# Will this change to a Trainium2 kernel pass its check?

The kernel runs 3 model parts in a row (nomic, lumina, bloom560) on the 8 cores of one Trainium2 chip. It is written with Tile and Bass and kept as a source tree under src/, which a build step joins into one file. The check builds it, runs it in the instruction-level simulator with the race detector on, and compares the outputs with a reference. The source before the change passes.

## The change

~~~diff
--- a/src/common/attention.py
+++ b/src/common/attention.py
@@ -1,15 +1,15 @@
 from src.common import pe
 from src.common.arena import Buffer
+from src.common.order import spread
 from src.common.small import columns
 from src.common.types import ACT, ALU, AX, BF, F32, P
 E = 64
 A = E + 1
 def shared(heads, keys, queries, last):
-    return [Buffer(f"att.{n}", [P, w], BF, 0, last, copies=heads) for n, w in (("kT", keys), ("qT", queries), ("qA", queries))]
-def clear(env, heads):
+    return [Buffer(f"att.{n}", [P, heads, w], BF, 0, last) for n, w in (("kT", keys), ("qT", queries), ("qA", queries))]
+def clear(env):
     for n in ("kT", "qT", "qA"):
-        for h in range(heads):
-            env.nc.gpsimd.memset(env.arena.one(f"att.{n}", h)[64:P, :], 0.0)
+        env.nc.gpsimd.memset(env.sb("att." + n)[64:P], 0.0)
 def buffers(pre, nt, nr, heads, first, last):
     return [
         Buffer(pre + "kv", [P, nr, 2 * heads, A], BF, first, last),
@@ -20,29 +20,31 @@
     def __init__(self, env, pre, nt, nr, heads, roles, mix, group):
         self.env, self.pre, self.nt, self.nr, self.heads, self.roles, self.mix, self.group = env, pre, nt, nr, heads, roles, mix, group
         self.kv, self.qn = env.sb(pre + "kv"), env.sb(pre + "qn")
-        self.kT, self.qT, self.qA = ([env.arena.one("att." + n, h)[:, 0:w] for h in range(heads)] for n, w in (("kT", nr * P), ("qT", nt * P), ("qA", nt * P)))
-        self.pt = {}
+        self.kT, self.qT, self.qA = (env.sb("att." + n)[:, :, 0:w] for n, w in (("kT", nr * P), ("qT", nt * P), ("qA", nt * P)))
+        self.pt, self.pv = {}, None
         env.nc.gpsimd.memset(self.kv[:, :, :, E:A], 1.0)
-    def flip(self, out, blocks, engine, role="tr0"):
-        rows = blocks[0].shape[1]
-        t = self.env.ps(self.roles[role], [rows, len(blocks), P], BF, self.pre + "tr")
-        for i, b in enumerate(blocks):
-            pe.transpose(self.env, t[:, i, :], b)
-        pe.copy(self.env, engine, out, t[:].rearrange("a n p -> a (n p)"))
-    def flip_keys(self, i, n):
-        for h in range(self.heads):
-            self.flip(self.kT[h][0:A, i * P : (i + n) * P], [self.kv[:, j, h, :] for j in range(i, i + n)], "act")
-    def flip_queries(self, i, n):
-        for h in range(self.heads):
-            self.flip(self.qT[h][0:E, i * P : (i + n) * P], [self.qn[:, j, h, 0:E] for j in range(i, i + n)], "dve")
+    def flip(self, out, source, i, n, height, engine):
+        t = self.env.ps(self.roles["tr0"], [height, n, self.heads, P], BF, self.pre + "tr")
+        for j in range(n):
+            for h in range(self.heads):
+                pe.transpose(self.env, t[:, j, h, :], source[:, i + j, h, 0:height])
+        to = out[0:height, :, i * P : (i + n) * P].rearrange("a h (j p) -> a j h p", p=P)
+        pe.copy(self.env, engine, to, t[:])
+    def flip_keys(self, i, n, engine="act"):
+        self.flip(self.kT, self.kv[:, :, 0 : self.heads, :], i, n, A, engine)
+    def flip_queries(self, i, n, engine="dve"):
+        self.flip(self.qT, self.qn, i, n, E, engine)
     def flip_shifted(self, h):
-        self.flip(self.qA[h][0:A, :], [self.qn[:, j, h, :] for j in range(self.nt)], "dve", "tr")
-    def row_max(self, h, t):
+        t = self.env.ps(self.roles["tr"], [A, self.nt, P], BF, self.pre + "tr")
+        for j in range(self.nt):
+            pe.transpose(self.env, t[:, j, :], self.qn[:, j, h, :])
+        pe.copy(self.env, "dve", self.qA[0:A, h, :], t[:].rearrange("a n p -> a (n p)"))
+    def row_max(self, h, t, role):
         env, r = self.env, self.nr * P
-        s = env.ps(self.roles["s"], [P, r], F32, self.pre + "s")
+        s = env.ps(self.roles[role], [P, r], F32, self.pre + "s")
         for j in range(0, r, 512):
             n = min(512, r - j)
-            env.nc.tensor.matmul(s[:, j : j + n], lhsT=self.qT[h][:, t * P : (t + 1) * P], rhs=self.kT[h][:, j : j + n], start=True, stop=True)
+            env.nc.tensor.matmul(s[:, j : j + n], lhsT=self.qT[:, h, t * P : (t + 1) * P], rhs=self.kT[:, h, j : j + n], start=True, stop=True)
         env.nc.vector.reduce_max(out=self.qn[:, t, h, E:A], in_=s[:], axis=AX.X, negate=True)
     def weights(self, h, r):
         env, n = self.env, self.nt * P // 2
@@ -50,30 +52,36 @@
             self.pt[h] = env.arena.next(self.pre + "PT")
         st = env.ps(self.roles["st"], [P, 2, 512], F32, self.pre + "st")
         for j in range(2):
-            env.nc.tensor.matmul(st[:, j, 0:n], lhsT=self.kT[h][:, r * P : (r + 1) * P], rhs=self.qA[h][:, j * n : (j + 1) * n], start=True, stop=True)
+            rhs = self.qA[:, h, j * n : (j + 1) * n]
+            env.nc.tensor.matmul(st[:, j, 0:n], lhsT=self.kT[:, h, r * P : (r + 1) * P], rhs=rhs, start=True, stop=True)
         env.nc.scalar.activation(out=self.pt[h][:, r, :].rearrange("p (j n) -> p j n", j=2), in_=st[:, :, 0:n], func=ACT.Exp, scale=0.125)
-    def values(self, h):
-        env, nc = self.env, self.env.nc
-        for t0 in range(0, self.nt, self.group):
-            n = min(self.group, self.nt - t0)
-            pv = env.ps(self.roles["pv"], [P, n, A], F32, self.pre + "pv")
-            for t in range(n):
-                at = (t0 + t) * P
-                pe.accumulate(env, pv[:, t, :], [(self.pt[h][:, r, at : at + P], self.kv[:, r, self.heads + h, :]) for r in range(self.nr)])
+    def value(self, h, t):
+        env, nc, t0 = self.env, self.env.nc, t - t % self.group
+        n = min(self.group, self.nt - t0)
+        if t == t0:
+            self.pv = env.ps(self.roles["pv"], [P, n, A], F32, self.pre + "pv")
+        pv = self.pv
+        pairs = [(self.pt[h][:, r, t * P : (t + 1) * P], self.kv[:, r, self.heads + h, :]) for r in range(self.nr)]
+        pe.accumulate(env, pv[:, t - t0, :], pairs)
+        if t - t0 == n - 1:
             inv = columns(env)[:, 0:n]
             nc.vector.reciprocal(inv, pv[:, :, E])
-            nc.vector.tensor_tensor(
-                out=self.mix[:, t0 : t0 + n, h * E : (h + 1) * E], in0=pv[:, :, 0:E], in1=inv.unsqueeze(2).to_broadcast([P, n, E]), op=ALU.mult
-            )
-    def run(self, beside):
+            out = self.mix[:, t0 : t0 + n, h * E : (h + 1) * E]
+            nc.vector.tensor_tensor(out=out, in0=pv[:, :, 0:E], in1=inv.unsqueeze(2).to_broadcast([P, n, E]), op=ALU.mult)
+    def run(self, beside=lambda h: None):
         for t in range(self.nt):
-            self.row_max(0, t)
+            self.row_max(0, t, "s0")
+        self.flip_shifted(0)
         for h in range(self.heads):
-            self.flip_shifted(h)
+            values = [(self.value, h - 1, t) for t in range(self.nt)] if h else []
+            tops = [(self.row_max, h + 1, t, "s") for t in range(self.nt)] if h + 1 < self.heads else []
             for r in range(self.nr):
                 self.weights(h, r)
-                if h + 1 < self.heads and r * self.nt // self.nr != (r - 1) * self.nt // self.nr:
-                    self.row_max(h + 1, r * self.nt // self.nr)
-            self.values(h)
+                spread(tops, self.nr - r - 1)
+                spread(values, self.nr - r - 2)
+            if h + 1 < self.heads:
+                self.flip_shifted(h + 1)
             beside(h)
+        for t in range(self.nt):
+            self.value(self.heads - 1, t)
 
--- a/src/common/consts.py
+++ b/src/common/consts.py
@@ -1,13 +1,13 @@
 from concourse.masks import make_identity
 from src.common.arena import Buffer
-from src.common.types import BF, F32, P
+from src.common.types import BF, P
 def buffers(last):
-    return [Buffer("c.ident", [P, P], BF, 0, last), Buffer("c.ones", [P, P], BF, 0, last), Buffer("c.onesf", [P, 1], F32, 0, last)]
+    return [Buffer("c.ident", [P, P], BF, 0, last), Buffer("c.ones", [P, P], BF, 0, last), Buffer("c.wide", [P, 512], BF, 0, last)]
 class Consts:
     def __init__(self, env):
         nc = env.nc
-        self.ident, self.ones, self.onesf = env.sb("c.ident"), env.sb("c.ones"), env.sb("c.onesf")
+        self.ident, self.ones, self.wide = env.sb("c.ident"), env.sb("c.ones"), env.sb("c.wide")
+        nc.vector.memset(self.ones[:], 1.0)
+        nc.vector.memset(self.wide[:], 1.0)
         make_identity(nc, self.ident[:])
-        nc.vector.memset(self.ones[:], 1.0)
-        nc.vector.memset(self.onesf[:], 1.0)
 
--- /dev/null
+++ b/src/common/order.py
@@ -0,0 +1,6 @@
+def spread(calls, steps):
+    n = -(-len(calls) // (steps + 1)) if steps >= 0 else len(calls)
+    for _ in range(n):
+        f, *args = calls.pop(0)
+        f(*args)
+
--- a/src/common/pe.py
+++ b/src/common/pe.py
@@ -1,4 +1,4 @@
-from src.common.types import ACT
+from src.common.types import ACT, F32
 def transpose(env, out, in_):
     n = in_.shape[0]
     env.nc.tensor.transpose(out, in_, env.consts.ident[0:n, 0:n])
@@ -13,4 +13,8 @@
         env.nc.vector.tensor_copy(out, in_)
     else:
         env.nc.gpsimd.tensor_copy(out, in_)
+def warm(env, role, n, tag):
+    t = env.ps(role, [128, 512], F32, tag)
+    for _ in range(n):
+        env.nc.tensor.matmul(t[:], lhsT=env.consts.ones[:], rhs=env.consts.wide[:], start=True, stop=True)
 
--- a/src/lumina/plan.py
+++ b/src/lumina/plan.py
@@ -6,7 +6,7 @@
 from src.lumina.config import BLOCK, D, HEADS, HIDDEN, KC, KZ, NR, NT
 MOD, BIAS, WIDE = (7, 1, 1), (6, 2, 1), (6, 1, 1)
 QKV, TR0 = (0, 2, 2), (6, 1, 2)
-ATT = {"s": (0, 2, 1), "st": (2, 2, 2), "pv": (6, 1, 1), "tr": (7, 1, 1), "tr0": TR0}
+ATT = {"s0": (0, 2, 3), "s": (0, 2, 1), "st": (2, 2, 2), "pv": (6, 1, 1), "tr": (7, 1, 1), "tr0": TR0}
 MIXT = (6, 1, 2)
 PROJ, ROWT = (0, 3, 1), (3, 1, 2)
 GATE, UP, HIDT, DOWN = (0, 1, 2), (2, 1, 2), (4, 1, 1), (5, 3, 1)
@@ -28,8 +28,8 @@
         Buffer("l.cc", [P, NR, 2, 64], BF, N_FFN, L_QKV),
         Buffer("l.ss", [P, NR, 2, 64], BF, N_FFN, L_QKV),
         Buffer("l.z", [P, 8, KZ, P], BF, N_OUT, L_QKV),
-        Buffer("l.raw", [P, 4, 2, HEADS, 64], BF, L_QKV, L_QKV, copies=2),
-        Buffer("l.sq", [P, 4, 2, HEADS, 64], BF, L_QKV, L_QKV, copies=2),
+        Buffer("l.raw", [P, 2, 2, HEADS, 64], BF, L_QKV, L_QKV, copies=3),
+        Buffer("l.sq", [P, 2, 2, HEADS, 64], BF, L_QKV, L_QKV, copies=3),
         Buffer("l.rope", [P, 2, HEADS, 64], BF, L_QKV, L_QKV, copies=4),
         Buffer("l.mix", [P, NT, HEADS * 64], BF, L_ATT, L_MIX),
         Buffer("l.send", [P, 8, 2, P], BF, L_ATT, L_MIX),
--- a/src/lumina/qkv.py
+++ b/src/lumina/qkv.py
@@ -5,7 +5,7 @@
 from src.lumina import plan
 from src.lumina.config import EPS, HEADS, KZ, NR
 from src.lumina.fold import KQ, W
-GROUP = 4
+GROUP = 2
 def project(env, att, i, raw, sq):
     z, w, row = env.sb("l.z"), env.sb("l.wf"), env.sb("l.brow")
     ps = env.ps(plan.QKV, [P, 2, 512], F32, "l.qkv")
@@ -16,25 +16,30 @@
     pe.copy(env, "act", raw, kq)
     env.nc.scalar.activation(out=sq, in_=kq, func=ACT.Square)
     pe.copy(env, "act", att.kv[:, i, HEADS:, 0:64], ps[:, 1, 0 : W - KQ].rearrange("p (h e) -> p h e", e=64))
-def turn(env, att, i, raw, sq):
+def scales(env, raw, sq):
     v, n, s = env.nc.vector, GROUP * 2 * HEADS, columns(env)
     var, rstd, tmp = s[:, 0:n], columns(env)[:, 0:n], s[:, n : 2 * n]
     v.reduce_sum(out=var, in_=sq.rearrange("p i a h e -> p (i a h) e"), axis=AX.X)
     v.tensor_scalar(out=var, in0=var, scalar1=1.0 / 64, scalar2=EPS, op0=ALU.mult, op1=ALU.add)
     rsqrt(env, var, rstd, tmp)
-    for j in range(GROUP):
-        a, b = (env.arena.next("l.rope")[:] for _ in range(2))
-        x = raw[:, j]
-        rope.turn(v, x, x, env.sb("l.cc")[:, i + j], env.sb("l.ss")[:, i + j], a, b)
-        for which, out in enumerate((att.kv[:, i + j, 0:HEADS, 0:64], att.qn[:, i + j, :, 0:64])):
-            at = (2 * j + which) * HEADS
-            v.tensor_tensor(out=out, in0=x[:, which], in1=rstd[:, at : at + HEADS].unsqueeze(2).to_broadcast([P, HEADS, 64]), op=ALU.mult)
+    return rstd
+def turn(env, att, i, j, raw, rstd):
+    v, x = env.nc.vector, raw[:, j]
+    a, b = (env.arena.next("l.rope")[:] for _ in range(2))
+    rope.turn(v, x, x, env.sb("l.cc")[:, i + j], env.sb("l.ss")[:, i + j], a, b)
+    for which, out in enumerate((att.kv[:, i + j, 0:HEADS, 0:64], att.qn[:, i + j, :, 0:64])):
+        at = (2 * j + which) * HEADS
+        v.tensor_tensor(out=out, in0=x[:, which], in1=rstd[:, at : at + HEADS].unsqueeze(2).to_broadcast([P, HEADS, 64]), op=ALU.mult)
 def run(env, att):
-    for i in range(0, NR, GROUP):
-        raw, sq = env.arena.next("l.raw"), env.arena.next("l.sq")
-        for j in range(GROUP):
-            project(env, att, i + j, raw[:, j], sq[:, j])
-        turn(env, att, i, raw[:], sq[:])
-        att.flip_keys(i, GROUP)
-        att.flip_queries(i, GROUP)
+    for i in range(0, NR + GROUP, GROUP):
+        if i < NR:
+            raw, sq = env.arena.next("l.raw"), env.arena.next("l.sq")
+            for j in range(GROUP):
+                project(env, att, i + j, raw[:, j], sq[:, j])
+            rstd = scales(env, raw[:], sq[:])
+            for j in range(GROUP):
+                turn(env, att, i, j, raw[:], rstd)
+        if i:
+            att.flip_queries(i - GROUP, GROUP)
+            att.flip_keys(i - GROUP, GROUP)
 
--- a/src/nomic/load.py
+++ b/src/nomic/load.py
@@ -15,7 +15,7 @@
 def start(env):
     nc, ins, w, xin = env.nc, env.ins, env.sb("n.wqkv"), env.sb("n.xin")
     for i, name in enumerate(("k", "v", "q")):
-        nc.sync.dma_start(out=w[:, :, i * 192 : (i + 1) * 192], in_=ins[f"nomic_w_{name}"].rearrange("(k p) c -> p k c", p=P))
+        nc.scalar.dma_start(out=w[:, :, i * 192 : (i + 1) * 192], in_=ins[f"nomic_w_{name}"].rearrange("(k p) c -> p k c", p=P))
     blocks = row_blocks(env)
     for at, n, row in blocks:
         nc.sync.dma_start(out=xin[:, at : at + n, :], in_=ins["nomic_x"][row(n * P), :].rearrange("(i p) c -> p i c", p=P))
--- a/src/nomic/plan.py
+++ b/src/nomic/plan.py
@@ -4,8 +4,8 @@
 from src.common.stream import Load
 from src.common.types import BF, F32, P
 from src.nomic.config import BLOCK, D, EXTRA, GROUPS, HEADS, HIDDEN, KC, MAIN, NR, NT, ROWS
-QKV, XT, TR0 = (0, 2, 2), (4, 1, 2), (6, 1, 2)
-ATT = {"s": (0, 3, 1), "st": (3, 2, 2), "pv": (7, 1, 1), "tr": (7, 1, 1), "tr0": TR0}
+QKV, XT, TR0, WARM = (0, 2, 2), (4, 1, 2), (6, 1, 2), (7, 1, 1)
+ATT = {"s0": (0, 3, 2), "s": (0, 3, 1), "st": (3, 2, 2), "pv": (7, 1, 1), "tr": (7, 1, 1), "tr0": TR0}
 MIXT = (5, 1, 2)
 PROJ_MAIN, PROJ_EXTRA, ROWT, SHARE = (0, 2, 1), (2, 1, 1), (4, 1, 1), (3, 1, 1)
 GATE, UP, DOWN_MAIN, DOWN_EXTRA = (0, 1, 2), (2, 1, 2), (4, 2, 1), (6, 1, 1)
--- a/src/nomic/qkv.py
+++ b/src/nomic/qkv.py
@@ -8,23 +8,28 @@
     kv, q = ps[:, 0, 0:384], ps[:, 1, 0:192]
     xt = [xT[:, k, i * P : (i + 1) * P] for k in range(KC)]
     pe.accumulate(env, kv, [(xt[k], w[:, k, 0:384]) for k in range(KC)])
-    pe.copy(env, "act", att.kv[:, i, :, 0:64], kv.rearrange("p (h e) -> p h e", e=64))
-    cc, ss = env.sb("n.cc")[:, i : i + 1, :], env.sb("n.ss")[:, i : i + 1, :]
-    turned = [att.kv[:, i, 0:HEADS, 0:64]]
     if i < NT:
         pe.accumulate(env, q, [(xt[k], w[:, k, 384:576]) for k in range(KC)])
+    pe.copy(env, "act", att.kv[:, i, :, 0:64], kv.rearrange("p (h e) -> p h e", e=64))
+    if i < NT:
         pe.copy(env, "act", att.qn[:, i, :, 0:64], q.rearrange("p (h e) -> p h e", e=64))
-        turned.append(att.qn[:, i, :, 0:64])
-    for x in turned:
-        a, b = (env.arena.next("n.rope")[:].unsqueeze(1) for _ in range(2))
-        x = x.unsqueeze(1)
-        rope.turn(nc.vector, x, x, cc, ss, a, b)
+def turn(env, att, i):
+    cc, ss = env.sb("n.cc")[:, i : i + 1, :], env.sb("n.ss")[:, i : i + 1, :]
+    for x in (att.kv[:, i, 0:HEADS, 0:64], att.qn[:, i, :, 0:64] if i < NT else None):
+        if x is not None:
+            a, b = (env.arena.next("n.rope")[:].unsqueeze(1) for _ in range(2))
+            rope.turn(env.nc.vector, x.unsqueeze(1), x.unsqueeze(1), cc, ss, a, b)
 def run(env, att):
-    for i in range(NR):
-        load.flip_x(env, i)
-        tile(env, att, i)
-        if i == NT - 1:
-            att.flip_queries(0, NT)
-            att.flip_keys(0, NT)
-    att.flip_keys(NT, NR - NT)
+    load.flip_x(env, 0)
+    for i in range(NR + 2):
+        if i + 1 < NR:
+            load.flip_x(env, i + 1)
+        if i < NR:
+            tile(env, att, i)
+            turn(env, att, i)
+        j = i - 2
+        if 0 <= j < NT:
+            att.flip_queries(j, 1)
+        if j >= 0 and j % 2:
+            att.flip_keys(j - 1, 2)
 
--- a/src/schedule.py
+++ b/src/schedule.py
@@ -1,10 +1,11 @@
 from contextlib import ExitStack
+from concourse import mybir
 from src.bloom560 import attend as battend
 from src.bloom560 import cache
 from src.bloom560 import ffn as bffn
 from src.bloom560 import plan as bplan
 from src.bloom560 import qkv as bqkv
-from src.common import attention, consts, segments, small
+from src.common import attention, consts, pe, segments, small
 from src.common.arena import Arena, Buffer
 from src.common.consts import Consts
 from src.common.exchange import Exchange
@@ -27,6 +28,7 @@
 from src.nomic import qkv as nqkv
 from src.nomic.config import HEADS, NR, NT
 LIMIT = 206 * 1024
+BY_HAND = {mybir.EngineType.PE, mybir.EngineType.DVE, mybir.EngineType.Activation}
 RING = 96 * 1024
 def run(env):
     with ExitStack() as stack:
@@ -35,22 +37,24 @@
         env.arena = Arena(stack, env.tc, buffers, LIMIT)
         env.pid = env.nc.partition_id()
         env.consts = Consts(env)
+        attention.clear(env)
         env.exchange = Exchange(env)
         ins = env.ins
+        att = attention.Attention(env, "n.", NT, NR, HEADS, nplan.ATT, env.sb("n.mix"), NT)
         nload.start(env)
         segments.start(env)
-        attention.clear(env, HEADS)
         modulate.start(env)
         nload.start_rows(env)
         fold.tables_start(env)
         loads = lplan.early_loads(ins) + nplan.loads(ins) + lplan.loads(ins, bplan.cache_loads(ins)) + bplan.loads(ins)
         env.stream = Stream(env, loads, "ring")
         env.stream.pump()
-        nomic(env)
-        lumina(env)
-        bloom(env)
-def nomic(env):
-    att = attention.Attention(env, "n.", NT, NR, HEADS, nplan.ATT, env.sb("n.mix"), NT)
+        with env.tc.manual_schedule(engines=BY_HAND):
+            nomic(env, att)
+            lumina(env)
+            bloom(env)
+def nomic(env, att):
+    pe.warm(env, nplan.WARM, 12, "n.warm")
     nqkv.run(env, att)
     att.run(lambda h: modulate.own_part(env) if h == 0 else None)
     nmix.send(env)
~~~

## Review

No result is in hand yet. The change moves attention buffers and load queues. How does src/schedule.py order the phases, and in which order are buffers and constants created before the change?

~~~text
$ cat -n src/schedule.py | sed -n '1,80p'
1	from contextlib import ExitStack
2	from src.bloom560 import attend as battend
3	from src.bloom560 import cache
4	from src.bloom560 import ffn as bffn
5	from src.bloom560 import plan as bplan
6	from src.bloom560 import qkv as bqkv
7	from src.common import attention, consts, segments, small
8	from src.common.arena import Arena, Buffer
9	from src.common.consts import Consts
10	from src.common.exchange import Exchange
11	from src.common.stages import L_ATT, LAST
12	from src.common.stream import Stream
13	from src.common.types import BF, P
14	from src.lumina import config as lconfig
15	from src.lumina import ffn as lffn
16	from src.lumina import finish as lfinish
17	from src.lumina import fold, modulate
18	from src.lumina import mix as lmix
19	from src.lumina import plan as lplan
20	from src.lumina import qkv as lqkv
21	from src.nomic import config as nconfig
22	from src.nomic import ffn as nffn
23	from src.nomic import finish as nfinish
24	from src.nomic import load as nload
25	from src.nomic import mix as nmix
26	from src.nomic import plan as nplan
27	from src.nomic import qkv as nqkv
28	from src.nomic.config import HEADS, NR, NT
29	LIMIT = 206 * 1024
30	RING = 96 * 1024
31	def run(env):
32	    with ExitStack() as stack:
33	        buffers = consts.buffers(LAST) + small.buffers(LAST) + segments.buffers(LAST) + attention.shared(HEADS, nconfig.ROWS, lconfig.ROWS, L_ATT) + [Buffer("ring", [P, RING // 2], BF, 0, LAST)]
34	        buffers += nplan.buffers() + lplan.buffers(LAST) + bplan.buffers()
35	        env.arena = Arena(stack, env.tc, buffers, LIMIT)
36	        env.pid = env.nc.partition_id()
37	        env.consts = Consts(env)
38	        env.exchange = Exchange(env)
39	        ins = env.ins
40	        nload.start(env)
41	        segments.start(env)
42	        attention.clear(env, HEADS)
43	        modulate.start(env)
44	        nload.start_rows(env)
45	        fold.tables_start(env)
46	        loads = lplan.early_loads(ins) + nplan.loads(ins) + lplan.loads(ins, bplan.cache_loads(ins)) + bplan.loads(ins)
47	        env.stream = Stream(env, loads, "ring")
48	        env.stream.pump()
49	        nomic(env)
50	        lumina(env)
51	        bloom(env)
52	def nomic(env):
53	    att = attention.Attention(env, "n.", NT, NR, HEADS, nplan.ATT, env.sb("n.mix"), NT)
54	    nqkv.run(env, att)
55	    att.run(lambda h: modulate.own_part(env) if h == 0 else None)
56	    nmix.send(env)
57	    nmix.project(env)
58	    nffn.up(env, lambda b: beside_nomic(env, b))
59	    nfinish.norm(env, *nffn.down(env))
60	    nfinish.hand_over(env, lconfig.EPS, env.sb("l.z"))
61	    nfinish.store(env)
62	def beside_nomic(env, b):
63	    if b == 0:
64	        fold.bias(env)
65	        fold.tables(env)
66	    elif b < 7:
67	        fold.weights(env, b - 1)
68	    else:
69	        for m in range(2, 6):
70	            modulate.widen(env, m)
71	def lumina(env):
72	    att = attention.Attention(env, "l.", lconfig.NT, lconfig.NR, lconfig.HEADS, lplan.ATT, env.sb("l.mix"), 4)
73	    lqkv.run(env, att)
74	    att.run(lambda h: None)
75	    lmix.send(env)
76	    lmix.project(env)
77	    cache.start(env)
78	    lfinish.finish(env, lffn.run(env, lambda b: beside_lumina(env, b)))
79	    bqkv.send_tokens(env, env.sb("l.y"))
80	    lfinish.store(env)
~~~

How does src/common/arena.py place SBUF buffers, their copies and their lifetimes?

~~~text
$ cat -n src/common/arena.py | sed -n '1,80p'
1	from src.common.types import BANK, size_of
2	ALIGN = 64
3	class Buffer:
4	    def __init__(self, name, shape, dtype, first, last, copies=1):
5	        self.name, self.shape, self.dtype, self.first, self.last, self.copies = name, list(shape), dtype, first, last, copies
6	        self.size = -(-size_of(shape, dtype) // ALIGN) * ALIGN
7	        self.offset = None
8	    @property
9	    def total(self):
10	        return self.size * self.copies
11	    def overlaps(self, other):
12	        return self.first <= other.last and other.first <= self.last
13	def pack(buffers, limit):
14	    placed, top = [], 0
15	    for b in sorted(buffers, key=lambda b: (-b.total, b.first)):
16	        at = 0
17	        for p in sorted((p for p in placed if p.overlaps(b)), key=lambda p: p.offset):
18	            if at + b.total <= p.offset:
19	                break
20	            at = max(at, p.offset + p.total)
21	        b.offset = at
22	        placed.append(b)
23	        top = max(top, at + b.total)
24	    assert top <= limit, f"SBUF plan needs {top} bytes of {limit}"
25	    return top
26	class Arena:
27	    def __init__(self, stack, tc, buffers, limit):
28	        self.used = pack(buffers, limit)
29	        self.plan = {b.name: b for b in buffers}
30	        assert len(self.plan) == len(buffers), "two buffers have one name"
31	        self.sbuf = stack.enter_context(tc.sbuf_pool(name="arena", bufs=1))
32	        self.psum = stack.enter_context(tc.psum_pool(name="banks", bufs=1))
33	        self.turn, self.kept, self.serial = {}, {}, 0
34	    def fresh(self, name, copy=0, shape=None, dtype=None):
35	        b = self.plan[name]
36	        self.serial += 1
37	        return self.sbuf.tile(shape or b.shape, dtype or b.dtype, name=f"{name.replace('.', '_')}_{self.serial}", offset=b.offset + copy * b.size)
38	    def one(self, name, copy=0):
39	        if (name, copy) not in self.kept:
40	            self.kept[name, copy] = self.fresh(name, copy)
41	        return self.kept[name, copy]
42	    def next(self, name):
43	        i = self.turn.get(name, 0)
44	        self.turn[name] = (i + 1) % self.plan[name].copies
45	        return self.fresh(name, i)
46	    def bytes_at(self, name, offset, shape, dtype):
47	        b = self.plan[name]
48	        assert offset + size_of(shape, dtype) <= b.total, (name, offset, shape)
49	        self.serial += 1
50	        return self.sbuf.tile(shape, dtype, name=f"{name.replace('.', '_')}_{self.serial}", offset=b.offset + offset)
51	    def bank(self, role, shape, dtype, tag):
52	        first, banks, tiles = role
53	        i = self.turn.get(role, 0)
54	        self.turn[role] = (i + 1) % tiles
55	        assert size_of(shape, dtype) <= banks * BANK, (tag, shape)
56	        self.serial += 1
57	        return self.psum.tile(shape, dtype, name=f"{tag.replace('.', '_')}_{self.serial}", offset=(first + i * banks) * BANK)
~~~

Arena's pack sorts by total size, then first stage, and asserts the limit. Where do docs describe manual scheduling and its deadlocks?

~~~text
$ grep -rnE 'manual_schedule|program order|deadlock' docs
(library or docs, not printed)
~~~

Arena.bank rotates banks for each role tuple and Arena.next rotates copies. Which banks, buffers and stages does src/nomic/plan.py hold?

~~~text
$ cat -n src/nomic/plan.py | sed -n '1,58p'
1	from src.common import attention, segments
2	from src.common.arena import Buffer
3	from src.common.stages import L_MIX, L_QKV, N_ATT, N_FFN, N_LOAD, N_MIX, N_OUT, N_QKV
4	from src.common.stream import Load
5	from src.common.types import BF, F32, P
6	from src.nomic.config import BLOCK, D, EXTRA, GROUPS, HEADS, HIDDEN, KC, MAIN, NR, NT, ROWS
7	QKV, XT, TR0 = (0, 2, 2), (4, 1, 2), (6, 1, 2)
8	ATT = {"s": (0, 3, 1), "st": (3, 2, 2), "pv": (7, 1, 1), "tr": (7, 1, 1), "tr0": TR0}
9	MIXT = (5, 1, 2)
10	PROJ_MAIN, PROJ_EXTRA, ROWT, SHARE = (0, 2, 1), (2, 1, 1), (4, 1, 1), (3, 1, 1)
11	GATE, UP, DOWN_MAIN, DOWN_EXTRA = (0, 1, 2), (2, 1, 2), (4, 2, 1), (6, 1, 1)
12	ZT = (0, 1, 1)
13	def buffers():
14	    rows, seg = MAIN + EXTRA, [segments.HEIGHT, D // segments.PARTS]
15	    return attention.buffers("n.", NT, NR, HEADS, N_QKV, N_ATT) + [
16	        Buffer("n.xin", [P, NR, D], BF, N_LOAD, N_QKV),
17	        Buffer("n.xT", [P, KC, ROWS], BF, N_LOAD, N_QKV),
18	        Buffer("n.xmain", [P, D], BF, N_LOAD, N_MIX),
19	        Buffer("n.xextra", seg, BF, N_LOAD, N_MIX),
20	        Buffer("n.cc", [P, NR, 64], BF, N_LOAD, N_QKV),
21	        Buffer("n.ss", [P, NR, 64], BF, N_LOAD, N_QKV),
22	        Buffer("n.rope", [P, HEADS, 64], BF, N_QKV, N_QKV, copies=4),
23	        Buffer("n.wqkv", [P, KC, 3 * HEADS * 64], BF, N_LOAD, N_QKV),
24	        Buffer("n.mix", [P, NT, HEADS * 64], BF, N_ATT, N_MIX),
25	        Buffer("n.sendm", [P, 8, 2, 64], BF, N_ATT, N_MIX),
26	        Buffer("n.sendx", [P, 8, 2, 16], BF, N_ATT, N_MIX),
27	        Buffer("n.recvm", [P, 2, 8, 64], BF, N_LOAD, N_MIX),
28	        Buffer("n.recvx", [P, 2, 8, 16], BF, N_LOAD, N_MIX),
29	        Buffer("n.vec", [P, 4, D], BF, N_LOAD, N_OUT),
30	        Buffer("n.vecx", [seg[0], 4, seg[1]], BF, N_LOAD, N_OUT),
31	        Buffer("n.hm", [P, D], BF, N_MIX, N_OUT),
32	        Buffer("n.hx", seg, BF, N_MIX, N_OUT),
33	        Buffer("n.ln", [P, D], F32, N_MIX, N_OUT, copies=2),
34	        Buffer("n.lnx", seg, F32, N_MIX, N_OUT, copies=2),
35	        Buffer("n.hT", [P, KC, rows], BF, N_MIX, N_FFN),
36	        Buffer("n.hid", [P, HIDDEN // P, rows], BF, N_FFN, N_FFN),
37	        Buffer("n.th", [P, 3, rows], BF, N_FFN, N_FFN, copies=2),
38	        Buffer("n.tmp", [P, 3, rows], F32, N_FFN, N_FFN, copies=2),
39	        Buffer("n.ym", [P, D], BF, N_OUT, L_MIX),
40	        Buffer("n.yx", seg, BF, N_OUT, N_OUT),
41	        Buffer("n.z", [P, D], BF, N_OUT, N_OUT),
42	        Buffer("n.zT", [P, KC, P], BF, N_OUT, N_OUT),
43	        Buffer("n.allm", [P, 8, D], BF, N_OUT, L_QKV),
44	        Buffer("n.allx", [seg[0], 8, seg[1]], BF, N_OUT, L_QKV),
45	    ]
46	def chunks(w, row, n):
47	    return w[row : row + n * P, :].rearrange("(k p) c -> p k c", p=P)
48	def loads(ins):
49	    wo = ins["nomic_w_o"].rearrange("(g r) c -> r g c", r=HEADS * 64)
50	    out = [Load("n.wo", [P, 2 * GROUPS, D], BF, [(lambda t: t[:, 0:GROUPS, :], wo[0:P]), (lambda t: t[0:64, GROUPS:, :], wo[P:])])]
51	    for b in range(HIDDEN // BLOCK):
52	        parts = []
53	        for i, w in enumerate(("nomic_w_gate", "nomic_w_up")):
54	            parts.append((lambda t, i=i: t[:, i], chunks(ins[w], 0, KC)[:, :, b * BLOCK : (b + 1) * BLOCK]))
55	        out.append(Load(f"n.gu{b}", [P, 2, KC, BLOCK], BF, parts))
56	    for b in range(HIDDEN // 512):
57	        out.append(Load(f"n.down{b}", [P, 4, D], BF, [(lambda t: t[:], chunks(ins["nomic_w_down"], b * 512, 4))]))
58	    return out
~~~

Arena.bank takes a role as first bank, bank count and tile count. Which roles and buffers does src/lumina/plan.py hold, and in which stages?

~~~text
$ cat -n src/lumina/plan.py | sed -n '1,71p'
1	from src.common import attention
2	from src.common.arena import Buffer
3	from src.common.stages import L_ATT, L_FFN, L_MIX, L_OUT, L_QKV, N_FFN, N_LOAD, N_MIX, N_OUT
4	from src.common.stream import Load
5	from src.common.types import BF, F32, P
6	from src.lumina.config import BLOCK, D, HEADS, HIDDEN, KC, KZ, NR, NT
7	MOD, BIAS, WIDE = (7, 1, 1), (6, 2, 1), (6, 1, 1)
8	QKV, TR0 = (0, 2, 2), (6, 1, 2)
9	ATT = {"s": (0, 2, 1), "st": (2, 2, 2), "pv": (6, 1, 1), "tr": (7, 1, 1), "tr0": TR0}
10	MIXT = (6, 1, 2)
11	PROJ, ROWT = (0, 3, 1), (3, 1, 2)
12	GATE, UP, HIDT, DOWN = (0, 1, 2), (2, 1, 2), (4, 1, 1), (5, 3, 1)
13	def buffers(last):
14	    w = 3 * HEADS * 64
15	    return attention.buffers("l.", NT, NR, HEADS, L_QKV, L_ATT) + [
16	        Buffer("l.cond", [P, 64], BF, N_LOAD, N_MIX),
17	        Buffer("l.rows", [KC, 2, P], BF, N_LOAD, N_MIX),
18	        Buffer("l.mod", [P, 9], F32, N_LOAD, N_MIX),
19	        Buffer("l.modall", [P, 8, 9], F32, N_LOAD, L_QKV),
20	        Buffer("l.mod0", [P, KC], BF, N_FFN, L_QKV),
21	        Buffer("l.diag", [P, 4, P], BF, N_FFN, N_FFN, copies=2),
22	        Buffer("l.wide", [P, 4, D], BF, N_FFN, L_OUT),
23	        Buffer("l.wf", [P, KZ, w], BF, N_FFN, L_QKV),
24	        Buffer("l.brow", [1, w], BF, N_FFN, L_QKV),
25	        Buffer("l.fold", [P, w], BF, N_FFN, N_FFN, copies=2),
26	        Buffer("l.angles", [P, 2, NR, 32], BF, N_LOAD, N_FFN),
27	        Buffer("l.gains", [P, 2, 64], BF, N_LOAD, N_FFN),
28	        Buffer("l.cc", [P, NR, 2, 64], BF, N_FFN, L_QKV),
29	        Buffer("l.ss", [P, NR, 2, 64], BF, N_FFN, L_QKV),
30	        Buffer("l.z", [P, 8, KZ, P], BF, N_OUT, L_QKV),
31	        Buffer("l.raw", [P, 4, 2, HEADS, 64], BF, L_QKV, L_QKV, copies=2),
32	        Buffer("l.sq", [P, 4, 2, HEADS, 64], BF, L_QKV, L_QKV, copies=2),
33	        Buffer("l.rope", [P, 2, HEADS, 64], BF, L_QKV, L_QKV, copies=4),
34	        Buffer("l.mix", [P, NT, HEADS * 64], BF, L_ATT, L_MIX),
35	        Buffer("l.send", [P, 8, 2, P], BF, L_ATT, L_MIX),
36	        Buffer("l.recv", [P, 2, 8, P], BF, L_ATT, L_MIX),
37	        Buffer("l.x1", [P, D], F32, L_MIX, L_OUT),
38	        Buffer("l.h", [P, D], BF, L_MIX, L_MIX),
39	        Buffer("l.ln", [P, D], F32, L_MIX, L_OUT),
40	        Buffer("l.hT", [P, KC, P], BF, L_MIX, L_FFN),
41	        Buffer("l.hid", [P, HIDDEN], BF, L_FFN, L_FFN),
42	        Buffer("l.hidT", [P, HIDDEN // P, P], BF, L_FFN, L_FFN),
43	        Buffer("l.th", [P, BLOCK], BF, L_FFN, L_FFN, copies=2),
44	        Buffer("l.tmp", [P, BLOCK], F32, L_FFN, L_FFN, copies=2),
45	        Buffer("l.y", [P, D], BF, L_OUT, last),
46	        Buffer("l.all", [P, 8, D], BF, L_OUT, last),
47	    ]
48	def chunks(w, row, n):
49	    return w[row : row + n * P, :].rearrange("(k p) c -> p k c", p=P)
50	def early_loads(ins):
51	    mod = ins["lumina_w_mod"]
52	    out = [Load(f"l.wmod{i}", [P, 2, 9 * P], BF, [(lambda t: t[:], chunks(mod, 2 * i * P, 2))]) for i in range(KC // 2)]
53	    parts = []
54	    for i, n in enumerate(("k", "q", "v")):
55	        parts.append((lambda t, i=i: t[:, :, i * 192 : (i + 1) * 192], chunks(ins["lumina_w_" + n], 0, KC)))
56	    return out + [Load("l.wqkv", [P, KC, 3 * HEADS * 64], BF, parts)]
57	def loads(ins, between):
58	    wo = ins["lumina_w_o"].rearrange("(r q) c -> q r c", q=HEADS * 64)
59	    out = []
60	    for i in range(4):
61	        two = slice(2 * i, 2 * i + 2)
62	        out.append(Load(f"l.wo{i}", [P, 2, 2, D], BF, [(lambda t: t[:, 0], wo[0:P, two]), (lambda t: t[0:64, 1], wo[P:, two])]))
63	    n = HIDDEN // BLOCK
64	    for b in range(n + 1):
65	        if b < n:
66	            cols = slice(b * BLOCK, (b + 1) * BLOCK)
67	            out += [Load(f"l.{w}{b}", [P, KC, BLOCK], BF, [(lambda t: t[:], chunks(ins["lumina_w_" + w], 0, KC)[:, :, cols])]) for w in ("gate", "up")]
68	        if b > 0:
69	            out += between if b == 2 else []
70	            out.append(Load(f"l.down{b - 1}", [P, 4, D], BF, [(lambda t: t[:], chunks(ins["lumina_w_down"], (b - 1) * BLOCK, 4))]))
71	    return out
~~~

The docs name 02-tile.md lines 184 to 194. The plans show pv, tr and TR0 sharing banks 6 and 7. Which order and slot waits does a manual region keep?

~~~text
$ cat -n docs/trainium-docs/programming-models/02-tile.md | sed -n '150,228p'
(library or docs, not printed)
~~~

By 02-tile.md line 206, the compile of a manual region ends in a deadlock where an instruction needs a pool slot whose release comes only from an instruction written later on its own engine. Arena.next rotates copies. How many PT copies does the attention buffer list give, and what runs between weights and values?

~~~text
$ cat -n src/common/attention.py | sed -n '1,78p'
1	from src.common import pe
2	from src.common.arena import Buffer
3	from src.common.small import columns
4	from src.common.types import ACT, ALU, AX, BF, F32, P
5	E = 64
6	A = E + 1
7	def shared(heads, keys, queries, last):
8	    return [Buffer(f"att.{n}", [P, w], BF, 0, last, copies=heads) for n, w in (("kT", keys), ("qT", queries), ("qA", queries))]
9	def clear(env, heads):
10	    for n in ("kT", "qT", "qA"):
11	        for h in range(heads):
12	            env.nc.gpsimd.memset(env.arena.one(f"att.{n}", h)[64:P, :], 0.0)
13	def buffers(pre, nt, nr, heads, first, last):
14	    return [
15	        Buffer(pre + "kv", [P, nr, 2 * heads, A], BF, first, last),
16	        Buffer(pre + "qn", [P, nt, heads, A], BF, first, last),
17	        Buffer(pre + "PT", [P, nr, nt * P], BF, last, last, copies=2),
18	    ]
19	class Attention:
20	    def __init__(self, env, pre, nt, nr, heads, roles, mix, group):
21	        self.env, self.pre, self.nt, self.nr, self.heads, self.roles, self.mix, self.group = env, pre, nt, nr, heads, roles, mix, group
22	        self.kv, self.qn = env.sb(pre + "kv"), env.sb(pre + "qn")
23	        self.kT, self.qT, self.qA = ([env.arena.one("att." + n, h)[:, 0:w] for h in range(heads)] for n, w in (("kT", nr * P), ("qT", nt * P), ("qA", nt * P)))
24	        self.pt = {}
25	        env.nc.gpsimd.memset(self.kv[:, :, :, E:A], 1.0)
26	    def flip(self, out, blocks, engine, role="tr0"):
27	        rows = blocks[0].shape[1]
28	        t = self.env.ps(self.roles[role], [rows, len(blocks), P], BF, self.pre + "tr")
29	        for i, b in enumerate(blocks):
30	            pe.transpose(self.env, t[:, i, :], b)
31	        pe.copy(self.env, engine, out, t[:].rearrange("a n p -> a (n p)"))
32	    def flip_keys(self, i, n):
33	        for h in range(self.heads):
34	            self.flip(self.kT[h][0:A, i * P : (i + n) * P], [self.kv[:, j, h, :] for j in range(i, i + n)], "act")
35	    def flip_queries(self, i, n):
36	        for h in range(self.heads):
37	            self.flip(self.qT[h][0:E, i * P : (i + n) * P], [self.qn[:, j, h, 0:E] for j in range(i, i + n)], "dve")
38	    def flip_shifted(self, h):
39	        self.flip(self.qA[h][0:A, :], [self.qn[:, j, h, :] for j in range(self.nt)], "dve", "tr")
40	    def row_max(self, h, t):
41	        env, r = self.env, self.nr * P
42	        s = env.ps(self.roles["s"], [P, r], F32, self.pre + "s")
43	        for j in range(0, r, 512):
44	            n = min(512, r - j)
45	            env.nc.tensor.matmul(s[:, j : j + n], lhsT=self.qT[h][:, t * P : (t + 1) * P], rhs=self.kT[h][:, j : j + n], start=True, stop=True)
46	        env.nc.vector.reduce_max(out=self.qn[:, t, h, E:A], in_=s[:], axis=AX.X, negate=True)
47	    def weights(self, h, r):
48	        env, n = self.env, self.nt * P // 2
49	        if r == 0:
50	            self.pt[h] = env.arena.next(self.pre + "PT")
51	        st = env.ps(self.roles["st"], [P, 2, 512], F32, self.pre + "st")
52	        for j in range(2):
53	            env.nc.tensor.matmul(st[:, j, 0:n], lhsT=self.kT[h][:, r * P : (r + 1) * P], rhs=self.qA[h][:, j * n : (j + 1) * n], start=True, stop=True)
54	        env.nc.scalar.activation(out=self.pt[h][:, r, :].rearrange("p (j n) -> p j n", j=2), in_=st[:, :, 0:n], func=ACT.Exp, scale=0.125)
55	    def values(self, h):
56	        env, nc = self.env, self.env.nc
57	        for t0 in range(0, self.nt, self.group):
58	            n = min(self.group, self.nt - t0)
59	            pv = env.ps(self.roles["pv"], [P, n, A], F32, self.pre + "pv")
60	            for t in range(n):
61	                at = (t0 + t) * P
62	                pe.accumulate(env, pv[:, t, :], [(self.pt[h][:, r, at : at + P], self.kv[:, r, self.heads + h, :]) for r in range(self.nr)])
63	            inv = columns(env)[:, 0:n]
64	            nc.vector.reciprocal(inv, pv[:, :, E])
65	            nc.vector.tensor_tensor(
66	                out=self.mix[:, t0 : t0 + n, h * E : (h + 1) * E], in0=pv[:, :, 0:E], in1=inv.unsqueeze(2).to_broadcast([P, n, E]), op=ALU.mult
67	            )
68	    def run(self, beside):
69	        for t in range(self.nt):
70	            self.row_max(0, t)
71	        for h in range(self.heads):
72	            self.flip_shifted(h)
73	            for r in range(self.nr):
74	                self.weights(h, r)
75	                if h + 1 < self.heads and r * self.nt // self.nr != (r - 1) * self.nt // self.nr:
76	                    self.row_max(h + 1, r * self.nt // self.nr)
77	            self.values(h)
78	            beside(h)
~~~

Att.run needs two PT copies and line 17 lists two. The new code creates n.mix before nload.start. Where do docs state when a tile placed by offset ends?

~~~text
$ grep -rnE offset= docs/trainium-docs/programming-models/02-tile.md
(library or docs, not printed)
~~~

Doc 02-tile.md line 48 ties a slot to its first write, so the early n.mix handle claims nothing. The packing needs all buffers alive with the larger c.wide. Which sizes and stages does src/bloom560/plan.py hold?

~~~text
$ cat -n src/bloom560/plan.py | sed -n '1,61p'
1	from src.bloom560.config import B, C, HIDDEN, KC, PAST, ROWS, VECS
2	from src.common.arena import Buffer
3	from src.common.stages import B_ATT, B_FFN, B_MIX, B_OUT, B_QKV, L_FFN, L_MIX, L_OUT
4	from src.common.stream import Load
5	from src.common.types import BF, F32, P
6	VEC, KFLIP = (4, 1, 1), (4, 1, 1)
7	XT, SUM, QKV, SCORE, NEW, PT, PV, WIDE = (0, 1, 1), (1, 1, 2), (3, 1, 1), (4, 1, 1), (5, 1, 1), (6, 1, 1), (7, 1, 1), (5, 1, 1)
8	OUT, UP, DOWN, YT = (0, 1, 1), (3, 1, 1), (4, 1, 1), (5, 1, 1)
9	def buffers():
10	    wide = [P, KC, B]
11	    return [
12	        Buffer("b.k", [P, B, C, P], BF, L_MIX, L_FFN),
13	        Buffer("b.v", [P, B, C, P], BF, L_MIX, B_ATT),
14	        Buffer("b.kT", [P, B, C, P], BF, L_FFN, B_ATT),
15	        Buffer("b.rows", [VECS, P], BF, L_MIX, L_FFN),
16	        Buffer("b.vec", [P, VECS], F32, L_FFN, B_OUT),
17	        Buffer("b.slope", [ROWS, 1], BF, L_MIX, L_FFN),
18	        Buffer("b.dist", [ROWS, PAST], F32, L_FFN, L_FFN),
19	        Buffer("b.alibi", [ROWS, PAST], F32, L_FFN, B_ATT),
20	        Buffer("b.sel", [ROWS, P], BF, L_FFN, B_ATT),
21	        Buffer("b.stack", [ROWS, B], BF, L_FFN, B_ATT),
22	        Buffer("b.qz", [P, B, ROWS], BF, L_FFN, B_ATT),
23	        Buffer("b.pz", [P, ROWS], BF, L_FFN, B_ATT),
24	        Buffer("b.x0", wide, BF, L_OUT, L_OUT),
25	        Buffer("b.xall", [P, 8, KC * B], BF, L_OUT, B_MIX),
26	        Buffer("b.f32", wide, F32, B_QKV, B_OUT, copies=6),
27	        Buffer("b.x1", wide, F32, B_MIX, B_OUT),
28	        Buffer("b.sq", wide, BF, B_QKV, B_FFN, copies=2),
29	        Buffer("b.h", wide, BF, B_QKV, B_FFN),
30	        Buffer("b.qkv", [P, 3, B], F32, B_QKV, B_ATT),
31	        Buffer("b.s", [ROWS, PAST + 1], F32, B_ATT, B_ATT, copies=2),
32	        Buffer("b.p", [ROWS, PAST + 1], BF, B_ATT, B_ATT),
33	        Buffer("b.pT", [P, C, ROWS], BF, B_ATT, B_ATT),
34	        Buffer("b.d", [ROWS, B], BF, B_ATT, B_ATT),
35	        Buffer("b.mix", [P, B], BF, B_ATT, B_MIX),
36	        Buffer("b.mixall", [P, 8, B], BF, L_OUT, B_MIX),
37	        Buffer("b.hid", [P, HIDDEN // P, B], BF, B_FFN, B_FFN),
38	        Buffer("b.part", wide, F32, B_FFN, B_OUT),
39	        Buffer("b.parts", [P, 8, KC * B], F32, L_OUT, B_OUT),
40	        Buffer("b.y", wide, BF, B_OUT, B_OUT),
41	        Buffer("b.out", [B, KC, P], BF, B_OUT, B_OUT),
42	    ]
43	def rows_of(w):
44	    return w.rearrange("(k p) c -> p k c", p=P)
45	def cache_loads(ins):
46	    out = []
47	    for n in "kv":
48	        src = ins[f"bloom560_{n}_past"]
49	        parts = []
50	        for c in range(C):
51	            for h in range(2):
52	                s = src[:, h].rearrange("b (p c) e -> p b c e", c=C)[:, :, c]
53	                parts.append((lambda t, c=c, h=h: t[:, :, c, h * 64 : (h + 1) * 64], s))
54	        out.append(Load(f"b.{n}", [P, B, C, P], BF, parts, buffer=f"b.{n}"))
55	    return out
56	def loads(ins):
57	    parts = [(lambda t, i=i: t[:, :, i * P : (i + 1) * P], rows_of(ins[f"bloom560_w_{n}"])) for i, n in enumerate("qkv")]
58	    out = [Load("b.wqkv", [P, KC, 3 * P], BF, parts)]
59	    out += [Load(f"b.wo{i}", [P, 4, KC * P], BF, [(lambda t: t[:], rows_of(ins["bloom560_w_o"])[:, 4 * i : 4 * i + 4])]) for i in range(2)]
60	    out.append(Load("b.up", [P, KC, HIDDEN], BF, [(lambda t: t[:], rows_of(ins["bloom560_w_up"]))]))
61	    return out + [Load("b.down", [P, HIDDEN // P, KC * P], BF, [(lambda t: t[:], rows_of(ins["bloom560_w_down"]))])]
~~~

Packing needs numbers: what do the configs, stages and segments set?

~~~text
$ grep -rnE '^[A-Z][A-Za-z_, 0-9]* = |Buffer\("s|return \[Buffer' src
src/main.py:3:ALL = ("core_a", "core_b", "hbm")
src/bloom560/config.py:1:B, D, PAST, HEADS, HIDDEN, EPS = 16, 1024, 512, 2, 512, 1e-5
src/bloom560/config.py:2:KC = D // 128
src/bloom560/config.py:3:C = PAST // 128
src/bloom560/config.py:4:ROWS = B * HEADS
src/bloom560/config.py:5:G_A, B_A, B_O, G_M, B_M, B_DOWN, B_Q, B_K, B_V, B_UP, VECS = 0, 8, 16, 24, 32, 40, 48, 49, 50, 51, 55
src/bloom560/plan.py:6:VEC, KFLIP = (4, 1, 1), (4, 1, 1)
src/bloom560/plan.py:7:XT, SUM, QKV, SCORE, NEW, PT, PV, WIDE = (0, 1, 1), (1, 1, 2), (3, 1, 1), (4, 1, 1), (5, 1, 1), (6, 1, 1), (7, 1, 1), (5, 1, 1)
src/bloom560/plan.py:8:OUT, UP, DOWN, YT = (0, 1, 1), (3, 1, 1), (4, 1, 1), (5, 1, 1)
src/bloom560/ffn.py:7:CUBE, ROOT = 0.044715, 0.7978845608028654
src/bloom560/cache.py:6:ROW_VECS = ("g_a", "b_a", "b_o", "g_m", "b_m", "b_down", "b_q", "b_k", "b_v", "b_up")
src/schedule.py:29:LIMIT = 206 * 1024
src/schedule.py:30:RING = 96 * 1024
src/common/stages.py:1:N_LOAD, N_QKV, N_ATT, N_MIX, N_FFN, N_OUT, L_QKV, L_ATT, L_MIX, L_FFN, L_OUT, B_QKV, B_ATT, B_MIX, B_FFN, B_OUT = range(16)
src/common/stages.py:2:LAST = B_OUT
src/common/arena.py:2:ALIGN = 64
src/common/small.py:3:WIDTH = 48
src/common/small.py:5:    return [Buffer("c.small", [P, WIDTH], F32, 0, last, copies=12)]
src/common/consts.py:5:    return [Buffer("c.ident", [P, P], BF, 0, last), Buffer("c.ones", [P, P], BF, 0, last), Buffer("c.onesf", [P, 1], F32, 0, last)]
src/common/attention.py:5:E = 64
src/common/attention.py:6:A = E + 1
src/common/attention.py:8:    return [Buffer(f"att.{n}", [P, w], BF, 0, last, copies=heads) for n, w in (("kT", keys), ("qT", queries), ("qA", queries))]
src/common/types.py:2:P = 128
src/common/types.py:3:CORES = 8
src/common/types.py:4:BF = mybir.dt.bfloat16
src/common/types.py:5:F32 = mybir.dt.float32
src/common/types.py:6:ACT = mybir.ActivationFunctionType
src/common/types.py:7:ALU = mybir.AluOpType
src/common/types.py:8:AX = mybir.AxisListType
src/common/types.py:9:BANK = 2048
src/common/types.py:10:EVERYONE = [list(range(CORES))]
src/common/rsqrt.py:3:GUESS = 0x5F3759DF
src/common/segments.py:3:ROWS, PARTS = 32, 3
src/common/segments.py:4:HEIGHT = ROWS * PARTS
src/common/segments.py:6:    return [Buffer("c.share", [HEIGHT, HEIGHT], F32, 0, last)]
src/nomic/config.py:1:ROWS, D, HIDDEN, EPS = 1280, 768, 3072, 1e-5
src/nomic/config.py:2:HEADS, GROUPS = 3, 4
src/nomic/config.py:3:MAIN, EXTRA = 128, 32
src/nomic/config.py:4:NT, NR = 5, 10
src/nomic/config.py:5:KC = D // 128
(69 lines in all)
~~~

Stages run from N_LOAD to B_OUT and c.small has 12 copies. The configs give nomic NT 5 and NR 10, so the pair flips at odd j cover rows 0 to 9. Does own_part interact with attention banks? What do start, own_part and widen in src/lumina/modulate.py run, and on which engines and tiles?

~~~text
$ cat -n src/lumina/modulate.py | sed -n '1,44p'
1	from src.common import pe
2	from src.common.types import ACT, ALU, BF, F32, P
3	from src.lumina import plan
4	from src.lumina.config import KC
5	def start(env):
6	    nc, rows = env.nc, env.sb("l.rows")
7	    nc.gpsimd.dma_start(out=rows[:, 0, :], in_=env.ins["lumina_cond"].rearrange("o (k p) -> (o k) p", p=P))
8	    nc.gpsimd.dma_start(out=rows[0:9, 1, :], in_=env.ins["lumina_b_mod"].rearrange("(k p) -> k p", p=P))
9	def own_part(env):
10	    nc, rows, c = env.nc, env.sb("l.rows"), env.sb("l.cond")
11	    t = env.ps(plan.MOD, [P, 2, KC], BF, "l.condt")
12	    pe.transpose(env, t[:, 0, :], rows[:, 0, :])
13	    pe.transpose(env, t[:, 1, 0:9], rows[0:9, 1, :])
14	    cond, bias, th, act = c[:, 0:12], c[:, 12:24], c[:, 24:36], c[:, 36:48]
15	    nc.vector.tensor_copy(cond, t[:, 0, :])
16	    nc.vector.tensor_copy(bias[:, 0:9], t[:, 1, 0:9])
17	    nc.scalar.activation(out=th, in_=cond, func=ACT.Tanh, scale=0.5)
18	    nc.vector.scalar_tensor_tensor(out=th, in0=th, scalar=1.0, in1=cond, op0=ALU.add, op1=ALU.mult)
19	    nc.vector.tensor_scalar(out=act, in0=th, scalar1=0.5, scalar2=None, op0=ALU.mult)
20	    ps = env.ps(plan.MOD, [P, 9], F32, "l.mod")
21	    for k in range(KC):
22	        w = env.stream.take(f"l.wmod{k // 2}")
23	        for b in range(9):
24	            first, last = k == 0 and b == 0, k == KC - 1
25	            nc.tensor.matmul(ps[:, b : b + 1], lhsT=w[:, k % 2, b * P : (b + 1) * P], rhs=act[:, k : k + 1], start=first, stop=last, skip_group_check=True)
26	        if k % 2:
27	            env.stream.done(f"l.wmod{k // 2}")
28	    mod = env.sb("l.mod")
29	    nc.vector.tensor_tensor(out=mod[:], in0=ps[:], in1=bias[:, 0:9], op=ALU.add)
30	    env.exchange.gather((env.sb("l.modall")[:], mod[:], "R p b -> S p R b"))
31	def column(env, m):
32	    return env.sb("l.modall")[:].rearrange("p r b -> p (r b)")[:, m * KC : (m + 1) * KC]
33	def widen(env, m):
34	    nc, wide, ident = env.nc, env.sb("l.wide"), env.consts.ident[:].unsqueeze(1).to_broadcast([P, 4, P])
35	    for j in range(0, KC, 4):
36	        d = env.arena.next("l.diag")
37	        nc.vector.tensor_tensor(out=d[:], in0=ident, in1=column(env, m)[:, j : j + 4].unsqueeze(2).to_broadcast([P, 4, P]), op=ALU.mult)
38	        ps = env.ps(plan.WIDE, [P, 4 * P], F32, "l.widen")
39	        nc.tensor.matmul(ps[:], lhsT=env.consts.ones[:], rhs=d[:].rearrange("p a b -> p (a b)"), start=True, stop=True)
40	        out = wide[:, m - 2, j * P : (j + 4) * P]
41	        if m == 4:
42	            nc.vector.tensor_scalar(out=out, in0=ps[:], scalar1=1.0, scalar2=None, op0=ALU.add)
43	        else:
44	            pe.copy(env, "act", out, ps[:])
~~~

own_part takes bank 7 twice outside an open pv tile, and KC is read at twelve columns there. The packing still lacks lumina's sizes: what are D, HIDDEN, BLOCK, KC, KZ, NR, NT and ROWS?

~~~text
$ cat -n src/lumina/config.py | sed -n '1,6p'
1	ROWS, D, HIDDEN, EPS = 1024, 1536, 4096, 1e-6
2	HEADS = 3
3	NT, NR = 8, 8
4	KC, KZ = 12, 6
5	BLOCK = 512
6	MODS = 6
~~~

Lumina's config gives D 1536, HIDDEN 4096, NT and NR 8, BLOCK 512. L_FFN weighs most in the packing. The name EngineType.DVE that BY_HAND uses stays unread. Does the changed kernel pass?

## Verdict

1. The change fixes PE, DVE and Activation order, delays values by one head, merges the att tiles, adds warm-up and repacks SBUF.
2. The early n.mix handle claims no bytes: 02-tile.md line 48 ties waits to first writes. The n.kv memset meets no buffer of nomic or lumina ending at N_LOAD.
3. PT: attention.py line 17 gives two copies. Values of head h-1 end before head h+1 writes its copy.
4. Nomic bank 7: spread empties the values at r = 4, before flip_shifted. s uses banks 0-2, st 3-6. Lumina's pv holds 6, tr 7, s and st 0-5. No open pv meets another tile, so the written order can run.
5. Nomic flips pairs at odd j, covering NR = 10. Rows 65 to 127 stay zero; qT row 64 too.
6. Columns: 12 copies; lumina's rstd is used before another columns call. Three raw copies rotate safely.
7. Memory: L_FFN weighs most. c.wide adds 960 bytes (1024 - 64). Simulating pack gives about 208,000 of 210,944 bytes, so it likely fits.
8. Open: the EngineType.DVE name and Pool order. Both likely hold. Weighed together, the kernel likely passes.

Forecast: passes.

## The check

~~~text
tile_stack_nomic_lumina_bloom560.py: 41 modules, 1307 lines
Relative error of output 0 in the simulator: 3.608e-03
Relative error of output 1 in the simulator: 4.289e-03
Relative error of output 2 in the simulator: 5.762e-03
1 passed
~~~

## What the pass rests on

The check passed with errors of 3.608e-03, 4.289e-03 and 5.762e-03, so the changed kernel passes. Values of the previous head now run beside the weights, so two PT tiles live at once. If the PT turn stays on copy 0, without repacking, does the build find a cycle?

The second PT copy guards the overlap of weights(h) with value(h - 1, t). With copy 0 for each head, the first exp of head 1 must wait for the last read of PT of head 0, which is value(0, 4) on PE. With NT 5 and NR 10 that call stands after weights(1, 2) in PE's written order. The matmuls of weights(1, 2) need the st banks that the waiting exp of weights(1, 0) still has to read, so a cycle closes and the kernel should fail as a deadlock at the build.

~~~diff
--- a/src/common/attention.py
+++ b/src/common/attention.py
@@ -49,7 +49,7 @@
     def weights(self, h, r):
         env, n = self.env, self.nt * P // 2
         if r == 0:
-            self.pt[h] = env.arena.next(self.pre + "PT")
+            self.pt[h] = env.arena.fresh(self.pre + "PT")
         st = env.ps(self.roles["st"], [P, 2, 512], F32, self.pre + "st")
         for j in range(2):
             rhs = self.qA[:, h, j * n : (j + 1) * n]
~~~

Likely a deadlock at the build: Tile's scheduler should report a tile slot wait on n_PT of head 1, and the 8 cores should never run.

~~~text
tile_stack_nomic_lumina_bloom560.py: 41 modules, 1307 lines
E   concourse.bass_interp.DeadlockException: Deadlock detected!
E   Tile ring_219_1608 (needed by I-1609, InstDMACopy from src/common/stream.py:33) is waiting for a slot of tag 'offset=27648 bytes=9216 bufs=1 align_bytes=32' of pool 'arena' (bufs=1); live tiles on the bytes of that tag's free slots: ring_28_212.
E   Tile ring_220_1611 (needed by I-1612, InstDMACopy from src/common/stream.py:33) is waiting for a slot of tag 'offset=36864 bytes=6144 bufs=1 align_bytes=32' of pool 'arena' (bufs=1); live tiles on the bytes of that tag's free slots: ring_28_212, ring_29_216.
E   Tile ring_221_1613 (needed by I-1614, InstDMACopy from src/common/stream.py:33) is waiting for a slot of tag 'offset=43008 bytes=6144 bufs=1 align_bytes=32' of pool 'arena' (bufs=1); live tiles on the bytes of that tag's free slots: ring_29_216.
E   Tile ring_222_1615 (needed by I-1616, InstDMACopy from src/common/stream.py:33) is waiting for a slot of tag 'offset=49152 bytes=6144 bufs=1 align_bytes=32' of pool 'arena' (bufs=1); live tiles on the bytes of that tag's free slots: ring_29_216, ring_30_219.
E   Tile ring_223_1617 (needed by I-1618, InstDMACopy from src/common/stream.py:33) is waiting for a slot of tag 'offset=55296 bytes=6144 bufs=1 align_bytes=32' of pool 'arena' (bufs=1); live tiles on the bytes of that tag's free slots: ring_30_219.
E   Tile ring_224_1619 (needed by I-1620, InstDMACopy from src/common/stream.py:33) is waiting for a slot of tag 'offset=61440 bytes=6144 bufs=1 align_bytes=32' of pool 'arena' (bufs=1); live tiles on the bytes of that tag's free slots: ring_30_219, ring_31_222.
E   Tile ring_225_1621 (needed by I-1622, InstDMACopy from src/common/stream.py:33) is waiting for a slot of tag 'offset=67584 bytes=6144 bufs=1 align_bytes=32' of pool 'arena' (bufs=1); live tiles on the bytes of that tag's free slots: ring_31_222, ring_32_225.
E   Tile ring_226_1623 (needed by I-1624, InstDMACopy from src/common/stream.py:33) is waiting for a slot of tag 'offset=73728 bytes=12288 bufs=1 align_bytes=32' of pool 'arena' (bufs=1); live tiles on the bytes of that tag's free slots: ring_32_225, ring_33_228.
E   Tile ring_227_1626 (needed by I-1627, InstDMACopy from src/common/stream.py:33) is waiting for a slot of tag 'offset=86016 bytes=12288 bufs=1 align_bytes=32' of pool 'arena' (bufs=1); live tiles on the bytes of that tag's free slots: ring_33_228.
E   Tile n_PT_127_837 (needed by I-841, InstActivation from src/common/attention.py:57) is waiting for a slot of tag 'offset=98304 bytes=12800 bufs=1 align_bytes=32' of pool 'arena' (bufs=1); all of that tag's slots are held by n_PT_102_629.
E   Tile n_st_133_877 (needed by I-878, InstMatmult from src/common/attention.py:56) is waiting for a slot of tag 'offset=6144 bytes=4096 bufs=1 align_bytes=32' of pool 'banks' (bufs=1); all of that tag's slots are held by n_st_128_838.
E   Tile ring_228_1629 (needed by I-1630, InstDMACopy from src/common/stream.py:33) is waiting for a slot of tag 'offset=0 bytes=12288 bufs=1 align_bytes=32' of pool 'arena' (bufs=1); live tiles on the bytes of that tag's free slots: ring_122_748, ring_123_787.
E   Tile ring_229_1632 (needed by I-1633, InstDMACopy from src/common/stream.py:33) is waiting for a slot of tag 'offset=12288 bytes=12288 bufs=1 align_bytes=32' of pool 'arena' (bufs=1); live tiles on the bytes of that tag's free slots: ring_123_787, ring_124_826.
E   If the tiles on a line above must be live at the same time, raise bufs= for their tag or give some of them another tag.
E   If tiles on the same bytes must be live at the same time, give one of them other bytes, for example with offset= or a larger ring window.
Core 0 deadlocked waiting for tile slot ring_219_1608 (space=SB, bytes=1179648, tag=Some("offset=27648 bytes=9216 bufs=1 align_bytes=32_arena_95")) in I-1609
Core 0 deadlocked waiting for tile slot ring_219_1608 (space=SB, bytes=1179648, tag=Some("offset=27648 bytes=9216 bufs=1 align_bytes=32_arena_95")) in I-1610
Core 0 deadlocked waiting for tile slot ring_220_1611 (space=SB, bytes=786432, tag=Some("offset=36864 bytes=6144 bufs=1 align_bytes=32_arena_95")) in I-1612
Core 0 deadlocked waiting for tile slot ring_221_1613 (space=SB, bytes=786432, tag=Some("offset=43008 bytes=6144 bufs=1 align_bytes=32_arena_95")) in I-1614
Core 0 deadlocked waiting for tile slot ring_222_1615 (space=SB, bytes=786432, tag=Some("offset=49152 bytes=6144 bufs=1 align_bytes=32_arena_95")) in I-1616
Core 0 deadlocked waiting for tile slot ring_223_1617 (space=SB, bytes=786432, tag=Some("offset=55296 bytes=6144 bufs=1 align_bytes=32_arena_95")) in I-1618
Core 0 deadlocked waiting for tile slot ring_224_1619 (space=SB, bytes=786432, tag=Some("offset=61440 bytes=6144 bufs=1 align_bytes=32_arena_95")) in I-1620
Core 0 deadlocked waiting for tile slot ring_225_1621 (space=SB, bytes=786432, tag=Some("offset=67584 bytes=6144 bufs=1 align_bytes=32_arena_95")) in I-1622
Core 0 deadlocked waiting for tile slot ring_226_1623 (space=SB, bytes=1572864, tag=Some("offset=73728 bytes=12288 bufs=1 align_bytes=32_arena_95")) in I-1624
Core 0 deadlocked waiting for tile slot ring_226_1623 (space=SB, bytes=1572864, tag=Some("offset=73728 bytes=12288 bufs=1 align_bytes=32_arena_95")) in I-1625
Core 0 deadlocked waiting for tile slot ring_227_1626 (space=SB, bytes=1572864, tag=Some("offset=86016 bytes=12288 bufs=1 align_bytes=32_arena_95")) in I-1627
Core 0 deadlocked waiting for tile slot ring_227_1626 (space=SB, bytes=1572864, tag=Some("offset=86016 bytes=12288 bufs=1 align_bytes=32_arena_95")) in I-1628
Core 0 deadlocked waiting for tile slot n_PT_127_837 (space=SB, bytes=1638400, tag=Some("offset=98304 bytes=12800 bufs=1 align_bytes=32_arena_95")) in I-841
Core 0 deadlocked waiting for tile slot n_st_133_877 (space=PSUM, bytes=524288, tag=Some("offset=6144 bytes=4096 bufs=1 align_bytes=32_banks_98")) in I-878
Core 0 deadlocked waiting for tile slot ring_228_1629 (space=SB, bytes=1572864, tag=Some("offset=0 bytes=12288 bufs=1 align_bytes=32_arena_95")) in I-1630
Core 0 deadlocked waiting for tile slot ring_228_1629 (space=SB, bytes=1572864, tag=Some("offset=0 bytes=12288 bufs=1 align_bytes=32_arena_95")) in I-1631
Core 0 deadlocked waiting for tile slot ring_229_1632 (space=SB, bytes=1572864, tag=Some("offset=12288 bytes=12288 bufs=1 align_bytes=32_arena_95")) in I-1633
Core 0 deadlocked waiting for tile slot ring_229_1632 (space=SB, bytes=1572864, tag=Some("offset=12288 bytes=12288 bufs=1 align_bytes=32_arena_95")) in I-1634
(cores stuck: [0]; every core's waits and its program are in check.log)
1 failed
~~~

## Why

In src/common/attention.py the changed run writes value(h - 1, t) between the weights calls of head h, so PT tiles of two heads are in use together. PT has copies=2, and Arena.next alternates them. The try put every head on copy 0, and the build deadlocked: n_PT_127_837, needed by the exp at line 57, waited for the slot held by n_PT_102_629, and n_st_133_877, needed by a matmul at line 56, for n_st_128_838, which that exp reads. On PE, value(0, 4), the last reader of head 0's PT, stands behind that matmul. The runs bear out the second copy; they do not isolate the bank roles or the memory placement.

With consecutive heads alternating between two PT copies both versions passed, while one copy under the interleaved order of values and weights deadlocked at the build.

Read before the verdict: src/schedule.py:1-80, src/common/arena.py:1-80, src/nomic/plan.py:1-58, src/lumina/plan.py:1-71, docs/trainium-docs/programming-models/02-tile.md:150-228, src/common/attention.py:1-78, src/bloom560/plan.py:1-61, src/lumina/modulate.py:1-44, src/lumina/config.py:1-6.
